# Will this change to a Trainium2 kernel pass its check?

The kernel runs 3 model parts in a row (gemma, jetmoe, whisper) on the 8 cores of one Trainium2 chip. It is written with Tile and Bass and kept as a source tree under src/, which a build step joins into one file. The check builds it, runs it in the instruction-level simulator with the race detector on, and compares the outputs with a reference. The source before the change passes.

## The change

~~~diff
--- a/src/jetmoe/plan.py
+++ b/src/jetmoe/plan.py
@@ -42,7 +42,7 @@
 DOWN_BANKS = ((0, 3), (3, 3), (6, 2), (8, 2), (10, 3), (13, 3))
 CUT_BANKS = ({DVE: 0, ACT: 1}, {DVE: 2, ACT: 3}, {DVE: 4}, {ACT: 5})
 TURN_BANKS = ((6, 7), (0, 1), (2, 3), (4, 5))
-SUM_BANKS = ({DVE: 2, ACT: 3}, {DVE: 6, ACT: 7}, {ACT: 0}, {ACT: 1})
-LATE_BANKS = (0, 1)
+SUM_BANKS = ({DVE: 2, ACT: 3}, {DVE: 6, ACT: 7}, {ACT: 6}, {ACT: 7})
+LATE_BANKS = (6, 7)
 LATE, KEPT = ("own", "small", "y_recv_last", "y_send_last"), ("near", "next", "own_last")
 
--- a/src/whisper/body.py
+++ b/src/whisper/body.py
@@ -24,7 +24,7 @@
     play(k, order, STAGES, background=k.bg)
 def first_residual(k):
     k.res1 = residual(k, k.xb, 4, 0, "x1")
-    o_projection(k, lambda: play_units(k, "K21 T30"), lambda: play_units(k, "T31"))
+    o_projection(k, lambda: play_units(k, "T50 K40"), lambda: play_units(k, "T51"))
 def second_residual(k):
     k.res2 = residual(k, k.x1f, 5, 2, "x2", more=6)
 def load_middle(k, n):
@@ -50,13 +50,14 @@
 def self_attention(k, finish):
     k.nc.scalar.preload_act_table_set("natural_log_exp_and_others")
     k.lnA, out = feature_columns(k, "tokens", k.rowsA, "lnA", "lnA", F32, NK)
+    play_units(k, "k_bias T00 T01 T10 K00 T11 K01 K10 K11 settle")
     ln1_normalize(k)
     out()
     next_loads(k)
-    keep_warm(k, 5, 4)
-    ln1_transpose(k)
     finish()
     keep_warm(k, 2, 4)
+    ln1_transpose(k)
+    keep_warm(k, 4, 4)
     constants(k)
     qkv_bias(k)
     out = residual_columns(k)
@@ -66,22 +67,21 @@
     more_constants(k)
     evacuate_qk(k)
     order = """
-        swap_c project:2 turn T00 T01 scores:0 scores:1 take_v k_bias K00a K01a warm:2:0 softmax:0 softmax:1
-        turn_p:0:1 warm:1:0 mix:0:1 gather_O K00b turn_c T10 scores:2 T11 softmax:2 K01b T20 turn_p:2 warm:1:4
-        mix:2 gather_C
+        swap_c project:2 turn T20 T21 scores:0 scores:1 take_v M0 softmax:0 softmax:1 K20 turn_p:0:1 warm:1:0 mix:0:1
+        gather_O T30 turn_c T31 scores:2 K21 softmax:2 K30 K31 turn_p:2 warm:1:4 mix:2 gather_C
     """
     play_units(k, order)
 def keys(k):
     k.vn = k.tile("w_out", "vn", [128, NF, 320])
     k.late = late_weights(k)
     order = """
-        row_tables late_constants K10 K11 T21 load_middle:0 M0 own K20 residual1 norms K30 load_middle:1
-        T40 K31 fold_cq
+        row_tables late_constants M2 load_middle:0 T40 own T41 residual1 norms load_middle:1 K41 fold_cq
     """
     play_units(k, order)
     k.bg.loads += k.late
+    k.bg.rate = 2
     order = """
-        T41 M2 spread_cq K40 swap_k:0:4 T50 T51 K41 cross_q K50- K51- M4- v_bias- swap_cq q_tiles settle swap_k:4:6
+        K50 spread_cq swap_k:0:4 K51 M4 cross_q v_bias- swap_cq q_tiles settle swap_k:4:6
     """
     play_units(k, order)
     k.kv_banks[:] = KV_BANKS[1]
--- a/src/whisper/loads.py
+++ b/src/whisper/loads.py
@@ -44,15 +44,15 @@
     mid = ins["w_o"][:, :].rearrange("(i r) c -> i r c", r=320)[:, 128:192].rearrange("i (s q) c -> i s (q c)", q=2)
     w_o = [Load([k.w_oO], [(k.w_oO[:, 0::2], wo[0:128]), (k.w_oO[:, 1::2], wo[192:320])])]
     w_o += [load(k.w_oC, mid, k.w_oC[:].rearrange("p q c -> p (q c)"))]
-    k.stream.section("ld_whisper", [*qkv, mem(0), *halves(k.w_ck, wck), mem(1)], in_flight=lambda i: 1)
-    k.next_loads = [*w_o, mem(2), mem(3)]
-    k.middle_loads = [[mem(4), mem(5)], halves(k.w_cv, wcv)]
+    k.stream.section("ld_whisper", [mem(0), *halves(k.w_ck, wck), mem(1), *qkv, mem(2)])
+    k.next_loads = [mem(3), *w_o, mem(4), mem(5)]
+    k.middle_loads = [[], halves(k.w_cv, wcv)]
 def next_loads(k):
     k.stream.section("ld_whisper2", k.next_loads, after=k.mark["x"], in_flight=lambda i: IN_FLIGHT)
 def late_weights(k):
     ins = k.ins
     k.w_cq = k.tile("w_cq", "w_cq", [P, NK, CW])
-    k.middle_loads[0].insert(1, load(k.w_cq, runs(ins["w_cq"][:, :])))
+    k.middle_loads[0].append(load(k.w_cq, runs(ins["w_cq"][:, :])))
     k.w_coO = k.tile("w_out", "w_coO", [P, N_CORES, CW])
     k.w_coC = k.tile("w_out", "w_coC", [64, 4, CW])
     wco = ins["w_co"][:, :].rearrange("(i r) c -> r i c", r=320)
~~~

## Review

Nothing has been printed yet beyond the change itself, which moves bank lists in src/jetmoe/plan.py and reorders units and loads in src/whisper. Which files make up src/, and where do body.py, loads.py and plan.py sit among them?

~~~text
$ wc -l src/*
     1 src/NAME
   206 src/build.py
    77 src/common/arena.py
    36 src/common/constants.py
   114 src/common/exchange.py
    24 src/common/hw.py
    52 src/common/norms.py
    34 src/common/order.py
    54 src/common/products.py
    28 src/common/program.py
    72 src/common/ring.py
    27 src/common/softmax.py
    41 src/common/stream.py
    47 src/common/sync.py
    47 src/common/topology.py
    48 src/common/vectors.py
    33 src/gemma/attention.py
    99 src/gemma/body.py
    29 src/gemma/config.py
    54 src/gemma/down.py
   104 src/gemma/layer.py
    52 src/gemma/loads.py
    48 src/gemma/mlp.py
    58 src/gemma/oproj.py
    32 src/gemma/plan.py
    82 src/gemma/qkv.py
   145 src/jetmoe/body.py
    49 src/jetmoe/combine.py
    53 src/jetmoe/config.py
    60 src/jetmoe/dispatch.py
    57 src/jetmoe/down.py
    60 src/jetmoe/layer.py
    31 src/jetmoe/loads.py
   134 src/jetmoe/overflow.py
    47 src/jetmoe/plan.py
   139 src/jetmoe/route.py
    64 src/jetmoe/routed.py
    72 src/jetmoe/shared.py
    11 src/main.py
    94 src/schedule.py
   132 src/whisper/body.py
    72 src/whisper/columns.py
    25 src/whisper/config.py
    76 src/whisper/cross_attn.py
    95 src/whisper/cross_kv.py
    48 src/whisper/cross_q.py
    31 src/whisper/layer.py
    66 src/whisper/loads.py
   110 src/whisper/mlp.py
    27 src/whisper/plan.py
    94 src/whisper/self_attn.py
    74 src/whisper/vectors.py
  3365 total
~~~

Apart from the diff, nothing of the source has been printed so far; the change touches the unit orders of src/whisper/body.py most. What does the old body.py hold in lines 1 to 80, and which helpers does it name?

~~~text
$ cat -n src/whisper/body.py | sed -n '1,80p'
1	from src.common.exchange import open_exchange
2	from src.common.hw import F32
3	from src.common.order import play
4	from src.common.products import keep_warm
5	from src.common.vectors import feature_columns
6	from src.whisper.columns import residual, residual_columns
7	from src.whisper.config import NF, NK
8	from src.whisper.cross_attn import (
9	    co_projection, cross_mix, cross_norm, cross_out, cross_scores, cross_softmax, cross_spread, cross_transpose,
10	    gather_cmix,
11	)
12	from src.whisper.cross_kv import kv_units, swap_k, swap_v
13	from src.whisper.cross_q import cross_q, cross_q_tiles, cross_qc_tile, fold_cq, spread_cq, swap_cq
14	from src.whisper.loads import first_loads, first_vectors, late_weights, next_loads, small_loads
15	from src.whisper.mlp import exchange_partials, final_residual, fold_up, gather_output, mlp, reduce_columns
16	from src.whisper.plan import KV_BANKS
17	from src.whisper.self_attn import (
18	    evacuate_qk, evacuate_v, gather_mixC, gather_mixO, ln1_normalize, ln1_transpose, o_projection, project_qkv,
19	    self_mix, self_mix_transpose, self_scores, self_softmax, self_transposes, self_transposes_c, swap_c,
20	)
21	from src.whisper.vectors import constants, late_constants, mask, more_constants, qkv_bias, row_tables
22	SENDS = 20
23	def play_units(k, order):
24	    play(k, order, STAGES, background=k.bg)
25	def first_residual(k):
26	    k.res1 = residual(k, k.xb, 4, 0, "x1")
27	    o_projection(k, lambda: play_units(k, "K21 T30"), lambda: play_units(k, "T31"))
28	def second_residual(k):
29	    k.res2 = residual(k, k.x1f, 5, 2, "x2", more=6)
30	def load_middle(k, n):
31	    k.stream.behind(k.middle_loads[n], k.bg.last)
32	def settle_units(k):
33	    k.bg.settle()
34	STAGES = dict(
35	    warm=keep_warm, more_constants=more_constants, row_tables=row_tables, late_constants=late_constants,
36	    swap_c=swap_c, project=project_qkv, take_v=evacuate_v, turn=self_transposes, turn_c=self_transposes_c,
37	    scores=self_scores, softmax=self_softmax, turn_p=self_mix_transpose, mix=self_mix, gather_O=gather_mixO,
38	    gather_C=gather_mixC, residual1=first_residual, residual2=second_residual, load_middle=load_middle,
39	    settle=settle_units, fold_cq=fold_cq, spread_cq=spread_cq, cross_q=cross_q, swap_cq=swap_cq, swap_k=swap_k,
40	    q_tiles=cross_q_tiles, qc_tile=cross_qc_tile, swap_v=swap_v, cross_scores=cross_scores,
41	    cross_softmax=cross_softmax, norm=cross_norm, turn_cross=cross_transpose, spread_norm=cross_spread,
42	)
43	def first_stages(k):
44	    first_vectors(k)
45	    small_loads(k)
46	def connect(k):
47	    received = k.received_tiles()
48	    k.ex = open_exchange(k, received, SENDS, 1, "b", patient=False)
49	    k.seen = [t for t in received if t is not k.OUT]
50	def self_attention(k, finish):
51	    k.nc.scalar.preload_act_table_set("natural_log_exp_and_others")
52	    k.lnA, out = feature_columns(k, "tokens", k.rowsA, "lnA", "lnA", F32, NK)
53	    ln1_normalize(k)
54	    out()
55	    next_loads(k)
56	    keep_warm(k, 5, 4)
57	    ln1_transpose(k)
58	    finish()
59	    keep_warm(k, 2, 4)
60	    constants(k)
61	    qkv_bias(k)
62	    out = residual_columns(k)
63	    project_qkv(k, 0)
64	    project_qkv(k, 1)
65	    out()
66	    more_constants(k)
67	    evacuate_qk(k)
68	    order = """
69	        swap_c project:2 turn T00 T01 scores:0 scores:1 take_v k_bias K00a K01a warm:2:0 softmax:0 softmax:1
70	        turn_p:0:1 warm:1:0 mix:0:1 gather_O K00b turn_c T10 scores:2 T11 softmax:2 K01b T20 turn_p:2 warm:1:4
71	        mix:2 gather_C
72	    """
73	    play_units(k, order)
74	def keys(k):
75	    k.vn = k.tile("w_out", "vn", [128, NF, 320])
76	    k.late = late_weights(k)
77	    order = """
78	        row_tables late_constants K10 K11 T21 load_middle:0 M0 own K20 residual1 norms K30 load_middle:1
79	        T40 K31 fold_cq
80	    """
~~~

Body.py line 12 takes kv_units, swap_k and swap_v from cross_kv.py. What do the T, K and M units do, and which tiles and PSUM banks do they use?

~~~text
$ cat -n src/whisper/cross_kv.py | sed -n '1,80p'
1	from src.common.hw import ACT, ALU, BF16, DVE, F32, P, ts
2	from src.common.order import Background
3	from src.common.products import accumulate, combine, take, take_shifted, transpose_all
4	from src.common.vectors import feature_blocks
5	from src.whisper.config import HF, NF, NK
6	from src.whisper.plan import KV_BANKS
7	from src.whisper.vectors import vector_units
8	def frames(f):
9	    return slice(P * f, P * f + P)
10	def transposes(k, f, half):
11	    def unit():
12	        ps = k.psum("memT", [P, 5, P], BF16, half)
13	        mem = feature_blocks(k.mem[f][:], NK)[:, ts(half, 5), :]
14	        last = transpose_all(k.nc, k.c.ident[:], [(ps[:, a, :], mem[:, a, :]) for a in range(5)])
15	        dst = k.memT[:, 5 * half : 5 * half + 5, frames(f)]
16	        return last, lambda: take(k.nc, (DVE, ACT)[half], dst, ps[:])
17	    return unit
18	def k_heads(k, f, n, bank):
19	    cell = {}
20	    dst, bias = k.kn[:, HF * n + P * f : HF * n + P * f + P], k.b_ckf[:, n : n + 1]
21	    cols = slice(192 * n, 192 * n + 128)
22	    def multiply(half):
23	        pairs = [(k.w_ck[half][:, a, cols], k.memT[:, 5 * half + a, frames(f)]) for a in range(5)]
24	        return accumulate(k.nc, cell["ps"][:], pairs, start=half == 0, stop=half == 1)
25	    def first():
26	        cell["ps"] = k.psum(bank(), [P, P])
27	        return multiply(0), None
28	    def second():
29	        last, ps = multiply(1), cell["ps"]
30	        return last, lambda: take_shifted(k.nc, (DVE, ACT)[n], dst, ps[:], bias)
31	    def whole():
32	        first()
33	        return second()
34	    return first, second, whole
35	def k_middle(k, f, bank):
36	    def unit():
37	        ps = k.psum(bank(), [P, P])
38	        for a in range(NK):
39	            for b in range(2):
40	                k.nc.tensor.matmul(
41	                    ps[64 * b : 64 * b + 64, :], lhsT=k.w_ck[a // 5][:, a % 5, 128:192],
42	                    rhs=k.memT[:, a, frames(f + b)], start=a == 0, stop=a == NK - 1,
43	                )
44	        def out():
45	            for b in range(2):
46	                rows = slice(64 * b, 64 * b + 64)
47	                take_shifted(k.nc, ACT, k.kco[0:64, frames(f + b)], ps[rows, :], k.b_ckf[rows, 2:3])
48	        return None, out
49	    return unit
50	def v_frames(k, f, bank):
51	    cell = {}
52	    def multiply(half):
53	        pairs = [(k.memT[:, a, frames(f)], k.w_cv[a // 5][:, a % 5, :]) for a in range(5 * half, 5 * half + 5)]
54	        return accumulate(k.nc, cell["ps"][:], pairs, start=half == 0, stop=half == 1)
55	    def first():
56	        cell["ps"] = k.psum(bank(), [P, 320])
57	        return multiply(0), None
58	    def second():
59	        last, ps = multiply(1), cell["ps"]
60	        return last, lambda: combine(k.nc, k.vn[:, f, :], ps[:], k.b_cvb[:], ALU.add)
61	    return first, second
62	def kv_units(k):
63	    k.kco = k.tile("vectors", "kco", [P, HF])
64	    k.b_ckf = k.tile("vectors", "b_ckf", [P, 3], F32)
65	    k.kv_banks = list(KV_BANKS[0])
66	    def bank():
67	        k.kv_banks.append(k.kv_banks.pop(0))
68	        return k.kv_banks[-1]
69	    units = dict(zip(("k_bias", "norms", "own", "v_bias"), vector_units(k, bank)))
70	    for f in range(NF):
71	        v = v_frames(k, f, bank)
72	        for n in range(2):
73	            units[f"T{f}{n}"] = transposes(k, f, n)
74	            for part, unit in zip(("a", "b", ""), k_heads(k, f, n, bank)):
75	                units[f"K{f}{n}{part}"] = unit
76	            units[f"V{f}{n}"] = v[n]
77	        if f % 2 == 0:
78	            units[f"M{f}"] = k_middle(k, f, bank)
79	    return Background(k.stream, units, reads)
80	def reads(name):
~~~

The listing gives order.py 34 lines, and body.py line 24 plays orders with a background. How does play treat a trailing dash, a unit name and the background's rate?

~~~text
$ cat -n src/common/order.py | sed -n '1,34p'
1	def run(steps, count=None):
2	    while count is None or count > 0:
3	        try:
4	            next(steps)
5	        except StopIteration:
6	            return
7	        if count is not None:
8	            count -= 1
9	def play(k, order, stages, steps=(), background=None):
10	    for word in order.split():
11	        name, *args = word.rstrip("*-").split(":")
12	        if name in steps:
13	            run(steps[name], None if word.endswith("*") else 1)
14	        elif background is not None and name in background.units:
15	            background.unit(name, load=not word.endswith("-"))
16	        else:
17	            stages[name](k, *(int(arg) if arg.isdigit() else arg for arg in args))
18	class Background:
19	    def __init__(self, stream, units, reads):
20	        self.stream, self.units, self.reads = stream, units, reads
21	        self.evacuate, self.pending, self.last = None, None, None
22	        self.loads, self.rate = [], 1
23	    def unit(self, name, load=True):
24	        assert self.pending not in self.reads(name), (self.pending, name)
25	        last, evacuate = self.units.pop(name)()
26	        self.settle()
27	        self.evacuate, self.pending, self.last = evacuate, name, last or self.last
28	        if self.loads and load:
29	            self.stream.behind(self.loads[: self.rate], self.last)
30	            del self.loads[: self.rate]
31	    def settle(self):
32	        if self.evacuate:
33	            self.evacuate()
34	        self.evacuate, self.pending = None, None
~~~

The listing shows whisper's plan.py with 27 lines, and body.py line 16 takes KV_BANKS from it. Which memory areas and banks does it give to the units that now run earlier?

~~~text
$ cat -n src/whisper/plan.py | sed -n '1,27p'
1	from src.common.arena import SLOT, area
2	REGIONS = dict(
3	    frames=area("D3"),
4	    memT=area("H0"),
5	    w_cv=area("D2", SLOT, 6400),
6	    frames_last=area("D0", 4768, SLOT),
7	    w_v=area("D2", 0, 3840),
8	    more=area("D2", 3840, 4352),
9	    vectors=area("F", 0, 11264),
10	    w_cq=area("H2", 19520, 3200),
11	    w_out=area("H1"),
12	    w_down=area("C", 0, 12800),
13	    probs=area("D1"),
14	    far=area("F G", 13920, 10656),
15	    near=area("A B", 0, 5120),
16	    tokens=area("H2", 0, 19520),
17	    x1=area("C", 12800, 5184),
18	    x2=area("D0", 4768 + SLOT, 5472),
19	)
20	BANKS = dict(
21	    lnA=5, hT=7, hT_act=5, b_qkv=2, x_columns=3, qk=6, v=7, qkT=5, qkcT=7, scores=(6, 5, 7), pT=6, mix=5,
22	    x_new=(5, 6), gram=7,
23	    memT=(0, 1), cq_rows=0, cq_spread=5, cq=7, cqT=7, cqcT=5,
24	    cross_scores=(0, 3), cross_pT=(0, 1, 3, 4), norm=0, cross_mix=(2, 5),
25	    up_rows=4, up=(0, 1, 2, 3, 4), down=(7, 5, 0), token_row=6, x_rows=7, reduced=4,
26	)
27	KV_BANKS = ([2, 3, 4], [6, 7])
~~~

Order.py lines 25 to 27 show background units with a one-unit delay for evacuation, and the change inserts settle at the end of the new early order. How does schedule.py interleave the whisper path with the other layers?

~~~text
$ cat -n src/schedule.py | sed -n '1,80p'
1	from src.common.hw import N_BANKS, P, POOL
2	from src.common.order import run
3	from src.gemma import body as gemma_body
4	from src.gemma.config import NT
5	from src.gemma.down import keep_own, store as store_rows
6	from src.gemma.layer import Gemma
7	from src.jetmoe import body as jetmoe_body
8	from src.jetmoe.combine import collect, store as store_moe
9	from src.jetmoe.config import AHEAD, D as MOE_WIDTH, LAST, TB
10	from src.jetmoe.dispatch import spare_columns
11	from src.jetmoe.layer import Jetmoe
12	from src.jetmoe.loads import load_gates, load_shared, load_shared_down
13	from src.jetmoe.plan import KEPT, LATE, LATE_BANKS
14	from src.jetmoe.route import route
15	from src.whisper import body as whisper_body
16	from src.whisper.config import D as TEXT_WIDTH, T as TEXT_TOKENS
17	from src.whisper.layer import Whisper
18	def schedule(program):
19	    with program.tc.manual_schedule():
20	        gemma = Gemma(program, program.outs[0])
21	        gemma_body.prologue(gemma)
22	        gemma_body.attention(gemma)
23	        moe = Jetmoe(program, program.outs[1], gemma.own_rows)
24	        gemma_body.projection_and_norm(gemma)
25	        gemma_body.first_units(gemma)
26	        load_gates(moe)
27	        load_shared(moe)
28	        feed(moe, range(4, 9))
29	        routing = route(moe)
30	        gemma_body.other_units(gemma, beside_units(moe, routing))
31	        gemma_body.output(gemma, beside_output(gemma, moe, routing))
32	        jetmoe_body.last_tile(moe)
33	        store_rows(gemma, NT - 1)
34	        gemma.ex_out.settle()
35	        gemma.free("late", "rows", "sums", "pair", "parts", "x1_own")
36	        jetmoe_body.connect(moe, [P, TEXT_WIDTH])
37	        jetmoe_body.shared_expert(moe)
38	        moe.free("ws")
39	        feed(moe, (9, 10), [i for i in range(9, len(moe.ring.pieces)) if i != 11])
40	        gemma.free("next")
41	        moe.routed_tiles()
42	        keep_own(gemma)
43	    jetmoe_body.routed_expert(moe)
44	    text = Whisper(program, program.outs[2], moe.following[0:TEXT_TOKENS, :])
45	    with program.tc.manual_schedule():
46	        jetmoe_body.down_and_sums(moe, lambda: whisper_body.first_stages(text))
47	        gemma.map.close()
48	        moe.map.let_go(*(bank for bank in range(N_BANKS) if bank not in LATE_BANKS))
49	        moe.free(*(region for region in moe.map.regions if region not in (*LATE, *KEPT)))
50	        whisper_body.token_path(
51	            text, lambda: jetmoe_body.finish_last(moe), lambda: collect(moe, (LAST,)),
52	            (lambda: store_moe(moe, AHEAD), lambda: store_moe(moe, (LAST,))),
53	        )
54	def feed(moe, slots, pieces=None, after=None):
55	    moe.slots(*slots)
56	    moe.ring.feed(f"ring{slots[0]}", pieces or slots, after)
57	def beside_units(moe, routing):
58	    def between(n):
59	        if n == NT:
60	            moe.program.rank(POOL)
61	        elif n == 2 * NT:
62	            feed(moe, (0,))
63	            load_shared_down(moe)
64	        elif n > 2 * NT:
65	            run(routing, 1)
66	    return between
67	def beside_output(gemma, moe, routing):
68	    def between(t):
69	        if t == 0:
70	            feed(moe, (1, 2))
71	            run(routing, 1)
72	        elif t == 1:
73	            run(routing)
74	        elif t == 2:
75	            store_rows(gemma, 0)
76	        elif t == NT - 1:
77	            store_rows(gemma, 1)
78	            gemma.own_tile()
79	            moe.x = [tile[:, 0:MOE_WIDTH] for tile in gemma.next]
80	            moe.x_own = gemma.own
~~~

Cross_kv.py line 79 passes a reads function whose body was cut at line 80, and order.py line 24 asserts pending not in reads. Which pending units does each name forbid?

~~~text
$ cat -n src/whisper/cross_kv.py | sed -n '79,95p'
79	    return Background(k.stream, units, reads)
80	def reads(name):
81	    return {f"T{name[1]}{half}" for half in range(2)} if name[0] in "KMV" else set()
82	def swap_k(k, lo, hi):
83	    at = slice(P * lo, P * hi)
84	    def moves(parity):
85	        other = (1 - parity) * HF
86	        return [(1, [(k.kx[:, at], k.kn[:, other + P * lo : other + P * hi]), (k.kcr[0:64, at], k.kco[0:64, at])])]
87	    k.ex.pair(moves)
88	def swap_v(k, lo, hi):
89	    tiles = range(lo, hi)
90	    def moves(parity):
91	        own, other = (0, 192) if parity == 0 else (192, 0)
92	        to_sibling = [(k.vr[:, f, 0:128], k.vn[:, f, other : other + 128]) for f in tiles]
93	        to_sibling += [(k.vr[:, f, 128:192], k.vn[:, f, 128:192]) for f in tiles]
94	        return [(1, to_sibling), (0, [(k.vo[:, f, :], k.vn[:, f, own : own + 128]) for f in tiles])]
95	    k.ex.pair(moves)
~~~

The change moves SUM_BANKS and LATE_BANKS; schedule.py line 48 keeps LATE_BANKS, and line 8 takes collect from src/jetmoe/combine.py. In which steps does combine.py write and read the banks of a group?

~~~text
$ cat -n src/jetmoe/combine.py | sed -n '1,49p'
1	from src.common.exchange import hand_over
2	from src.common.hw import P, SP, ts
3	from src.common.products import accumulate, take
4	from src.common.topology import arms
5	from src.jetmoe.config import GROUPS, IN_SBUF, OWN, TB, batch_columns, in_batch
6	from src.jetmoe.plan import SUM_BANKS
7	def send_rows(k, i):
8	    return k.ex.scatter_rows(k.y_recv[i][:], k.y_send[i][:], later=True)
9	def sum_places(k, g):
10	    width, (_, at) = GROUPS[g][1] * P // len(SUM_BANKS[g]), in_batch(g)
11	    for n, (which, b) in enumerate(SUM_BANKS[g].items()):
12	        yield slice(at + n * width, at + (n + 1) * width), k.bank[b][0:OWN, 0:width], which
13	def own_rows(k, cols):
14	    return [(k.pick_own[:], k.x_own[:, cols])]
15	def own_terms(k, cols):
16	    return [*own_rows(k, cols), (k.c.ident[0:OWN, 0:OWN], k.s_recv[:, cols])]
17	def start_sums(k, g, terms_of=own_terms):
18	    at = batch_columns(in_batch(g)[0]).start
19	    for cols, ob, _ in sum_places(k, g):
20	        terms = terms_of(k, slice(at + cols.start, at + cols.stop))
21	        accumulate(k.nc, ob, terms, stop=False, skip_group_check=True)
22	def finish_sums(k, g):
23	    i = in_batch(g)[0]
24	    for cols, ob, _ in sum_places(k, g):
25	        pairs = [(k.weigh[:, u, :], k.y_recv[i][:, u, cols]) for u in range(2)]
26	        accumulate(k.nc, ob, pairs, start=False, skip_group_check=True)
27	    for cols, ob, which in sum_places(k, g):
28	        take(k.nc, which, k.own[i][:, cols], ob)
29	def collect(k, batches):
30	    def part(i, own, near, far):
31	        def slot(rank):
32	            if rank < IN_SBUF[i]:
33	                return near[ts(rank % 2, OWN), rank // 2, :]
34	            return far[ts(rank - IN_SBUF[i], OWN), :]
35	        return slot, own[:], [near[:]] + ([far[:, :]] if far is not None else [])
36	    k.ex_root.to_root([part(i, k.own[i], k.near[i], k.far[i]) for i in batches], everyone=True)
37	def hand_on(k, i):
38	    cols, width = batch_columns(i), k.following.shape[1]
39	    if cols.start < width:
40	        n = min(cols.stop, width) - cols.start
41	        hand_over(k.ex, k.following, k.own[i][0:OWN:TB, 0:n], slice(cols.start, cols.start + n))
42	def store(k, batches):
43	    for core in arms(k.tc, [SP]):
44	        for i, near, far in [(i, k.near[i], k.far[i]) for i in batches] if core.rank == 0 else ():
45	            out, first = k.out[:, batch_columns(i)].rearrange("(b q) f -> b q f", b=TB), IN_SBUF[i] * OWN // TB
46	            for b in range(TB):
47	                k.stream.store((out[b, 0:first].rearrange("(a q) f -> q a f", q=P // TB), near[b::TB]))
48	            if far is not None:
49	                k.stream.store((out[:, first:], far[:, :].rearrange("(q b) f -> b q f", b=TB)))
~~~

The schedule calls jetmoe_body.down_and_sums at line 46 and hands finish_last into the whisper path at line 51. In what order does jetmoe body.py issue the down, turn and sum steps?

~~~text
$ cat -n src/jetmoe/body.py | sed -n '60,139p'
60	    nc = k.nc
61	    with section(k.tc, "gate") as done:
62	        k.shape_reg = nc.tensor.shape_register(0)
63	        nc.tensor.move_shape([k.shape_reg], [[(1, k.n_slots)]])
64	        shared_activate(k, TB - 1, p)
65	        evacuate_gathered(k, range(BLOCKS_BEFORE, ND - 1), signal=p.blocks)
66	        gate_projection(k, p)
67	        activate_gate(k, p)
68	        used = [k.hsT, k.hs_last, k.sg_last, k.rstd, k.c.ident, k.sg, k.hT, k.gT, k.slot_rstd, *k.bank]
69	        done(p.tile3, 4, *used, *k.ring.read())
70	def up_start_section(k, p):
71	    with section(k.tc, "up_start") as done:
72	        p.up = Projection(k, p, 1)
73	        up_projection_start(k, p)
74	        done(p.started, 1, k.hT, *k.bank, *k.ring.read())
75	def up_section(k, p):
76	    with section(k.tc, "up") as done:
77	        up_projection_rest(k, p)
78	        take_shared_rows(k, p)
79	        multiply_up(k, p)
80	        done(p.sent, TB, k.s_send, k.hs_all, k.wsd)
81	        done(p.summed, TB, k.hid, k.c.zeros, *k.bank, *k.ring.read())
82	        done(p.upped, N_BANKS, k.sg, k.hT)
83	def down_section(k, p):
84	    with section(k.tc, "down") as done:
85	        for i, groups in enumerate(BATCHES):
86	            done(p.rows[groups[-1]], 2, k.y_send[i])
87	        done(p.rows[N_GROUPS - 1], 2, k.yw, k.c.ident, k.hid, *k.bank)
88	        for n, i in enumerate(k.ring.last_pieces()):
89	            done(p.spent, n + 1, k.ring.slots[i % k.ring.n])
90	        p.down = Reader(k.ring, k.nc.tensor, p, 2 * N_PIECES, len(DOWN), P, spent=p.spent)
91	        down_pieces(k, p, range(0, COMPLETE[0] + 2))
92	        turn_windows(k, p, 0)
93	        turn_windows(k, p, 1)
94	        down_pieces(k, p, range(COMPLETE[0] + 2, len(DOWN)))
95	        turn_windows(k, p, 2)
96	        turn_windows(k, p, 3)
97	        for which in (DVE, ACT):
98	            for groups in ((0, 1), (2, 3)):
99	                for g in groups:
100	                    cut_windows(k, p, g, which)
101	                for g in groups:
102	                    copy_rows(k, p, g, which)
103	        k.nc.gpsimd.wait_ge(k.ring.freed, SEND_BEHIND)
104	def routed_expert(k):
105	    p = k.p
106	    gate_section(k, p)
107	    k.hidden += shared_gather_send(k, slice((TB - 1) * P, TB * P))
108	    load_window_starts(k)
109	    up_start_section(k, p)
110	    for arrival in k.hidden:
111	        k.ex_hidden.arrive(arrival)
112	    up_section(k, p)
113	    k.free("hs_all")
114	def overflow_check(k):
115	    flag = k.nc.values_load(k.flag[:], min_val=0, max_val=N_CORES * E + E)
116	    with k.tc.If(flag > 0):
117	        recompute_dense(k)
118	def down_and_sums(k, between):
119	    down_section(k, k.p)
120	    k.free(*(f"slot{i}" for i in range(k.ring.n)))
121	    k.finished_tiles()
122	    shared_rows_exchange(k)
123	    k.rows = {i: send_rows(k, i) for i in AHEAD}
124	    k.ex_root = open_exchange(k, k.finished, len(BATCHES), 0, "c")
125	    for i in AHEAD:
126	        for g in BATCHES[i]:
127	            start_sums(k, g)
128	        finish_batch(k, i)
129	        hand_on(k, i)
130	    between()
131	    for g in BATCHES[LAST]:
132	        start_sums(k, g)
133	    k.rows[LAST] = send_rows(k, LAST)
134	    k.ex_root.meet(*k.finished)
135	    k.ex.settle()
136	    overflow_check(k)
137	    collect(k, AHEAD)
138	def finish_batch(k, i):
139	    k.ex.arrive(k.rows[i])
~~~

The combine.py lines 17 to 26 start a sum in a bank and finish it later, and jetmoe body.py lines 131 to 136 run overflow_check between them for LAST, whose banks are now 6 and 7. Does overflow.py write banks 6 or 7 in its branch?

~~~text
$ cat -n src/jetmoe/overflow.py | sed -n '1,80p'
1	import concourse.bass as bass
2	from src.common.exchange import gather_over_cores, sum_over_cores
3	from src.common.hw import AF, ALU, AX, BF16, F32, I32, N_CORES, P, SP, ts
4	from src.common.norms import rsqrt_by_root, square_sum
5	from src.common.products import accumulate, combine, product
6	from src.common.vectors import feature_blocks
7	from src.jetmoe.combine import own_rows, own_terms, start_sums
8	from src.jetmoe.config import (
9	    AHEAD, BATCHES, CAP, D, E, EPS, LAST, ND, NF, OWN, ROWS, T, TB, WIN, batch_columns,
10	)
11	N = N_CORES + 1
12	CHUNK = 256
13	def overflow_limits(k):
14	    pool = k.nc.gpsimd
15	    k.groups = k.small("groups", [P, N])
16	    pool.tensor_tensor(k.groups[:, 0:N_CORES], k.before[:, 1:N], k.before[:, 0:N_CORES], ALU.subtract)
17	    pool.memset(k.groups[:, N_CORES:N], 1.0)
18	    part = k.small("limit_i", [N, 1], I32)
19	    pool.iota(part[:], pattern=[[1, 1]], base=0, channel_multiplier=1)
20	    k.limit = k.small("limit", [N, 1], F32)
21	    pool.tensor_scalar(k.limit[:], part[:], float(N_CORES), float(CAP - WIN), ALU.is_equal, ALU.mult)
22	    pool.tensor_scalar(k.limit[:], k.limit[:], float(WIN), None, ALU.add)
23	def overflow_products(k, ps):
24	    product(k.nc, ps[0:N, 64 : 64 + E], k.groups[:], k.total[:])
25	def overflow_counts(k, ps):
26	    over = k.small("over", [N, E + 1], F32)
27	    k.nc.vector.tensor_scalar(over[:, 0:E], ps[0:N, 64 : 64 + E], k.limit[:], None, ALU.is_gt)
28	    k.nc.vector.tensor_reduce(over[:, E : E + 1], over[:, 0:E], AX, ALU.add)
29	    k.over = k.small("over16", [N, 1])
30	    k.nc.vector.tensor_copy(k.over[:], over[:, E : E + 1])
31	def overflow_flag(k, ps):
32	    product(k.nc, ps[0:1, 80:81], k.over[:], k.groups[0:N, N_CORES:N])
33	    k.flag = k.small("flag", [1, 1], I32)
34	    k.nc.vector.tensor_copy(k.flag[:], ps[0:1, 80:81])
35	def recompute_dense(k):
36	    nc = k.nc
37	    k.x_all = nc.dram_tensor("dense_x", [N_CORES * T, k.x_rows.shape[1]], BF16)
38	    gather_over_cores(k.tc, k.x_rows, k.x_all)
39	    part = nc.dram_tensor("dense_part", [T, D], F32)
40	    total = nc.dram_tensor("dense_total", [T, D], F32)
41	    scratch = dense_tiles(k)
42	    with k.tc.For_i(0, T, P) as t0:
43	        weight = normalize(k, scratch, t0)
44	        with k.tc.For_i(0, NF, 1) as f:
45	            hidden_block(k, scratch, f)
46	        with k.tc.For_i(0, D, CHUNK) as c0:
47	            down_chunk(k, scratch, c0, weight, part[bass.ds(t0, P), bass.ds(c0, CHUNK)])
48	    k.free("dense", "dense_w")
49	    add_owned(k, part)
50	    sum_over_cores(k.tc, part, total)
51	    replace_rows(k, total)
52	def dense_tiles(k):
53	    def tile(name, shape, dtype=BF16, region="dense"):
54	        return k.tile(region, "dense_" + name, shape, dtype)
55	    flat = k.yw[:].rearrange("p a u s r -> p (a u s r)")
56	    return dict(
57	        x=flat, sg=k.sg[:].rearrange("p f s -> p (f s)"),
58	        h=tile("h", [P, D])[:], w=[tile(f"w{m}", [P, ND, P], region="dense_w") for m in range(2)],
59	        wd=tile("wd", [P, NF, CHUNK]),
60	        gates=tile("gates", [P, E]), mine=tile("mine", [P, E], F32),
61	        **{name: tile(name, [P, 1], F32)[:] for name in ("weight", "ssq", "eps", "std", "rstd")},
62	    )
63	def normalize(k, s, t0):
64	    nc, dve, dma = k.nc, k.nc.vector, k.nc.sync.dma_start
65	    width = k.x_all.shape[1]
66	    for r in range(N_CORES):
67	        rows = s["x"][ts(r, ROWS), 0 : N_CORES * width].rearrange("i (c f) -> i c f", f=width)
68	        dma(out=rows, in_=k.x_all[bass.ds(t0 + r * T, P), :].rearrange("(c i) f -> i c f", i=ROWS))
69	    x = s["x"][:, 0:D]
70	    dma(out=s["gates"][:], in_=k.ins["gates"][bass.ds(t0, P), :])
71	    combine(nc, s["mine"][:], s["gates"][:], k.is_mine[:], ALU.mult)
72	    dve.tensor_reduce(s["weight"], s["mine"][:], AX, ALU.add)
73	    square_sum(nc, x, s["ssq"], s["h"])
74	    dve.memset(s["eps"], EPS)
75	    rsqrt_by_root(nc, s["rstd"], s["ssq"], D, s["eps"], s["std"])
76	    dve.tensor_scalar(s["h"], x, s["rstd"], None, ALU.mult)
77	    blocks = feature_blocks(s["h"], ND)
78	    for j in range(ND):
79	        tb = k.bank[j % 2][:].bitcast(BF16)[:, 0:P]
80	        nc.tensor.transpose(tb, blocks[:, j, :], k.c.ident[:])
~~~

Body.py line 139 cut finish_batch and finish_last was not printed. Which regions does finish_last free, and what stands between start_sums, finish_sums and let_go of the late banks?

~~~text
$ cat -n src/jetmoe/body.py | sed -n '136,145p'
136	    overflow_check(k)
137	    collect(k, AHEAD)
138	def finish_batch(k, i):
139	    k.ex.arrive(k.rows[i])
140	    for g in BATCHES[i]:
141	        finish_sums(k, g)
142	def finish_last(k):
143	    finish_batch(k, LAST)
144	    k.map.let_go()
145	    k.free(*LATE)
~~~

The overflow.py line 79 shows the dense branch transposing into banks 0 and 1, the old late banks, and line 7 imports start_sums there. Do lines 80 to 134 write banks 6 or 7, and do they restart the sums of LAST?

~~~text
$ cat -n src/jetmoe/overflow.py | sed -n '80,134p'
80	        nc.tensor.transpose(tb, blocks[:, j, :], k.c.ident[:])
81	        dve.tensor_scalar(k.hT[:, j, 0:P], tb, k.gT[:, j : j + 1], None, ALU.mult)
82	    return s["weight"]
83	def hidden_block(k, s, f):
84	    nc, sg = k.nc, s["sg"][:, 0:P]
85	    for m, name in enumerate(("w_gate", "w_up")):
86	        v = k.ins[name][:, :, :].rearrange("o (p j) f -> p (o j) f", p=P)
87	        nc.sync.dma_start(out=s["w"][m][:], in_=v[:, :, bass.ds(f * P, P)])
88	        ps = k.bank[2 * m + 2][:, 0:P]
89	        accumulate(nc, ps, [(s["w"][m][:, j, :], k.hT[:, j, 0:P]) for j in range(ND)])
90	        if m == 0:
91	            nc.scalar.activation(sg, ps, AF.Silu)
92	        else:
93	            hid = k.hid[:].rearrange("p f s -> p (f s)")
94	            combine(nc, hid[:, bass.ds(f * CAP, P)], ps, sg, ALU.mult)
95	def down_chunk(k, s, c0, weight, out):
96	    v = k.ins["w_down"][:, :, :].rearrange("o (fb p) d -> p (o fb) d", p=P)
97	    k.nc.sync.dma_start(out=s["wd"][:], in_=v[:, :, bass.ds(c0, CHUNK)])
98	    ps = k.bank[6][:, 0:CHUNK]
99	    accumulate(k.nc, ps, [(k.hid[:, f, 0:P], s["wd"][:, f, :]) for f in range(NF)])
100	    rows = s["sg"][:, CHUNK : 2 * CHUNK]
101	    k.nc.vector.tensor_scalar(rows, ps, weight, None, ALU.mult)
102	    k.nc.sync.dma_start(out=out, in_=rows)
103	def owned(k, tensor):
104	    rank = k.program.rank(SP)
105	    return [(k.dense_own[b::TB, :], tensor[bass.ds(rank * ROWS + b * P, ROWS), :]) for b in range(TB)]
106	def add_owned(k, part):
107	    k.dense_own = own = k.tile("dense_w", "dense_own", [OWN, D], F32)
108	    rows = owned(k, part)
109	    for here, there in rows:
110	        k.nc.sync.dma_start(out=here, in_=there)
111	    for c in range(4):
112	        ps = k.bank[c][0:OWN, :]
113	        accumulate(k.nc, ps, own_terms(k, ts(c, 512)))
114	        combine(k.nc, own[:, ts(c, 512)], own[:, ts(c, 512)], ps, ALU.add)
115	    for here, there in rows:
116	        k.nc.sync.dma_start(out=there, in_=here)
117	def replace_rows(k, total):
118	    nc = k.nc
119	    for here, there in owned(k, total):
120	        nc.sync.dma_start(out=here, in_=there)
121	    for i in AHEAD:
122	        nc.vector.tensor_copy(k.own[i][:], k.dense_own[:, batch_columns(i)])
123	    cols, rank = batch_columns(LAST), k.program.rank(SP)
124	    rows = k.tile("dense", "dense_rows", [P, cols.stop - cols.start], F32)
125	    for b in range(TB):
126	        mine = slice(32 * b, 32 * b + ROWS)
127	        nc.sync.dma_start(out=rows[mine, :], in_=total[bass.ds(rank * ROWS + b * P, ROWS), cols])
128	        nc.vector.tensor_copy(k.x_own[mine, cols], rows[mine, :])
129	    nc.vector.memset(k.weigh[:], 0.0)
130	    for g in BATCHES[LAST]:
131	        start_sums(k, g, own_rows)
132	    x = k.tile("dense", "dense_next", k.following.shape, F32)
133	    k.nc.sync.dma_start(out=x[:], in_=total[0 : x.shape[0], 0 : x.shape[1]])
134	    k.nc.vector.tensor_copy(k.following[:], x[:])
~~~

Overflow.py lines 79, 88, 98 and 112 write banks 0 to 4 and 6, and lines 129 to 131 restart the LAST sums afterwards. Does the check on the changed kernel build, order and match as the traced lines suggest?

## Verdict

1. The change holds banks 6 and 7 for the LAST sums, plays frames 0 and 1 before ln1, and loads mem0, w_ck and mem1 first, without in-flight waits.
2. Banks: until finish_last releases 6 and 7 (body.py 142-145), the traced units use 5 (lnA), 0, 1 and 2-4; the hT allocation on 7 now follows finish(). Groups 2 and 3 start after finish_batch of AHEAD has read 6 and 7; Tile likely orders the overwrite.
3. Dense branch: down_chunk writes bank 6 (overflow.py 98), but lines 130-131 restart the LAST sums afterwards.
4. Pending evacuations: M0 follows T00-T11, M2 follows T20-T31, M4 follows T40-T51, each settled; own settles at T41 before residual1, norms at K41 before fold_cq. M0, M2 and K00-K31 settle before swap_k:0:4.
5. Late loads: three units at rate 2 issue 6, as six at rate 1 did.
6. The weightiest risk, bank 6 or 7 overwritten while held, should not fire.

Forecast: passes.

## The check

~~~text
tile_stack_gemma_jetmoe_whisper_b.py: 50 modules, 3210 lines
Relative error of output 0 in the simulator: 8.000e-03
Relative error of output 1 in the simulator: 9.049e-03
Relative error of output 2 in the simulator: 1.021e-02
1 passed
~~~

## What the pass rests on

The check passed with relative errors 8.000e-03, 9.049e-03 and 1.021e-02, and no bank conflict fired. The settle after K11 empties bank 3, the second of the kv banks, before x_columns takes it. Which docs lines say what happens to a tile at a given offset when another is placed over it and the old one is read?

~~~text
$ grep -rnE 'offset=|overlap|released|stale' docs
(library or docs, not printed)
~~~

Line 45 of schedule.py opens a manual schedule for the whisper path. Which lib lines name manual_schedule?

~~~text
$ grep -rnE 'potentially conflicting|waiting for tile slot|uninitialized|released tile|use after release|manual_schedule' lib/concourse
(library or docs, not printed)
~~~

Nothing of products.py has been printed, so keep_warm, turned and turn_into have not been seen. Which bank does keep_warm write, and does turned allocate its PSUM tile before the transposes?

~~~text
$ cat -n src/common/products.py | sed -n '40,54p'
40	    return nc.vector.tensor_tensor(out=dst, in0=a, in1=b, op=op)
41	def scaled_sum(nc, dst, a, scale, b, op=ALU.add, **more):
42	    return nc.vector.scalar_tensor_tensor(out=dst, in0=a, scalar=scale, in1=b, op0=ALU.mult, op1=op, **more)
43	def turned(k, use, srcs, turn=0):
44	    rows, cols = srcs[0].shape
45	    ps = k.psum(use, [cols, len(srcs), rows], BF16, turn)
46	    transpose_all(k.nc, k.c.ident[0:rows, 0:rows], [(ps[:, j, :], src) for j, src in enumerate(srcs)])
47	    return ps
48	def turn_into(k, dst, use, srcs, which=DVE, turn=0):
49	    return take(k.nc, which, dst, turned(k, use, srcs, turn)[:])
50	def keep_warm(k, n, bank=None, into=None):
51	    ps = into if into is not None else k.psum(bank, [P, 2 * ZEROS])
52	    out = ps[:, 0 : 2 * ZEROS].rearrange("p (a n) -> p a n", a=2)
53	    for _ in range(n):
54	        k.nc.tensor.matmul(out, k.c.zeros[:, 0:P], k.c.zero_columns(2 * ZEROS), start=True, stop=True)
~~~

The docs grep pointed to docs/trainium-docs/programming-models/02-tile.md line 48 on tiles at hand-placed offsets, and products.py line 45 shows turned allocating just before its transposes. What waits does a first write get on the bytes of an older overlapped tile?

~~~text
$ cat -n docs/trainium-docs/programming-models/02-tile.md | sed -n '26,62p'
(library or docs, not printed)
~~~

The lib grep pointed to lib/concourse/tile_rust.pyi line 667 for manual_schedule. Does a manual schedule keep the issue order?

~~~text
$ cat -n lib/concourse/tile_rust.pyi | sed -n '660,715p'
(library or docs, not printed)
~~~

The docs page says that a hand-placed tile is first written after the last use of older tiles written on its bytes, and it also lists cases that stop the compile; the stub did not show whether issue order is kept. The sharper choice is finish() before ln1_transpose, which frees banks 6 and 7 before hT takes 7. Does the build refuse the kernel once the two are swapped?

The change keeps the LAST sums in banks 6 and 7 (LATE_BANKS) instead of 0 and 1, so that the early T units may use 0 and 1. Whisper's plan puts hT in bank 7, hence finish_last, which ends the sums and calls let_go, must come before ln1_transpose. With ln1_transpose first, its turned() call asks for bank 7 while the MoE layer still holds it. Arena.bank (arena.py) should then stop the build with an assertion, before any core runs.

~~~diff
--- a/src/whisper/body.py
+++ b/src/whisper/body.py
@@ -54,9 +54,9 @@
     ln1_normalize(k)
     out()
     next_loads(k)
+    ln1_transpose(k)
     finish()
     keep_warm(k, 2, 4)
-    ln1_transpose(k)
     keep_warm(k, 4, 4)
     constants(k)
     qkv_bias(k)
~~~

Likely refused at the build: an AssertionError from Arena.bank should say that whisper_hT would be on bank 7, one of the banks 6 and 7 that the MoE layer holds; the simulator should not start.

~~~text
tile_stack_gemma_jetmoe_whisper_b.py: 50 modules, 3210 lines
src/main.py:11: in tile_stack_gemma_jetmoe_whisper_b_kernel
src/schedule.py:50: in schedule__schedule
src/whisper/body.py:129: in whisper_body__token_path
src/whisper/body.py:57: in whisper_body__self_attention
src/whisper/self_attn.py:24: in whisper_self_attn__ln1_transpose
src/common/products.py:45: in common_products__turned
src/common/program.py:26: in psum
src/common/arena.py:77: in bank
src/common/arena.py:47: in bank
E   AssertionError: whisper_hT on banks {7}, which {6: 'jetmoe', 7: 'jetmoe'} hold
1 failed
~~~

## Why

In src/jetmoe/plan.py the change moves LATE_BANKS from 0 and 1 to 6 and 7, so T00 to T11 can take PSUM banks 0 and 1 before finish() in src/whisper/body.py. finish() calls jetmoe's finish_last: it ends the LAST sums, and k.map.let_go() releases 6 and 7. The change puts ln1_transpose, whose PSUM tile hT goes to bank 7, after it. The changed kernel passed; with only ln1_transpose moved ahead of finish(), Arena.bank stopped the build because jetmoe still held bank 7. This isolates the order for hT alone: no run separates the early T and K units, the load order or the settles.

In these versions, a whisper allocation on a bank that jetmoe still held failed at the build, and the kernel passed where whisper allocated only banks not held or already let go.

Read before the verdict: src/whisper/body.py:1-80, src/whisper/cross_kv.py:1-80, src/common/order.py:1-34, src/whisper/plan.py:1-27, src/schedule.py:1-80, src/whisper/cross_kv.py:79-95, src/jetmoe/combine.py:1-49, src/jetmoe/body.py:60-139, src/jetmoe/overflow.py:1-80, src/jetmoe/body.py:136-145, src/jetmoe/overflow.py:80-134.
